# Will this change to a Trainium2 kernel pass its check?

The kernel runs 4 model parts in a row (falcon, t5enc, olmo, t5dec) on the 8 cores of one Trainium2 chip. It is written with Tile and Bass and kept as a source tree under src/, which a build step joins into one file. The check builds it, runs it in the instruction-level simulator with the race detector on, and compares the outputs with a reference. The source before the change passes.

## The change

~~~diff
--- a/src/olmo/layer.py
+++ b/src/olmo/layer.py
@@ -25,7 +25,7 @@
     def __init__(self, program, ins, out):
         super().__init__(program, ins, out, PLAN)
         self.sc, self.pr, self.pn, self.pts, self.x2ps, self.yn = {}, {}, {}, {}, {}, {}
-        self.gu, self.fs, self.gu_fresh, self.ys = {}, {}, set(), []
+        self.w, self.gu, self.fs, self.gu_fresh, self.ys = {}, {}, {}, set(), []
     def load_tables(self):
         with self.nc.allow_non_contiguous_dma(reason="rows of 128 bytes"):
             self.stream(table_loads(self), together=True, name="olmo_tables")
@@ -43,8 +43,6 @@
     def qkv(self, x):
         self.xT, self.xown = [t.rearrange("p (k t) -> p k t", t=P) for t in x.tiles], x.own
         attention_tiles(self)
-        self.gate_up = gate_up_loads(self)
-        self.stream(self.gate_up[:GATE_UP_EARLY], in_flight=IN_FLIGHT, name="olmo_gate_up")
         self.nc.scalar.preload_act_table_set("natural_log_exp_and_others")
         q0 = self.bank(0, [P, CW], F32, "q0")
         project(self, q0, "w_q", 0)
@@ -65,6 +63,8 @@
     def attention(self, fill):
         fill(0, 7)
         qk_scales(self, 6)
+        self.gate_up = gate_up_loads(self)
+        self.stream(self.gate_up[:GATE_UP_EARLY], behind=self.ex.arrived["ssq"], name="olmo_gate_up")
         for i in range(NT):
             scale_keys(self, i)
         for i in range(NT):
--- a/src/olmo/plan.py
+++ b/src/olmo/plan.py
@@ -13,10 +13,10 @@
     "mix_all0": 32, "mix_all1": 36, "y_all0": 40, "y_all1": 44.125, "y_own0": 48.25, "y_own1": 48.78125, "ssq_all": 49.5,
     **{f"{name}{i}": 66 + 4 * i + n for n, name in enumerate(TABLES) for i in range(NT)},
     "wd0": 58, "wd1": 66, "wd2": 148, "wd3": 196,
-    "sel4": 90.78125,
+    "sel4": 202,
     "ang": 163.0625, "gq": 203.5, "gk": 204, "ga": 95, "gm": 95.5,
     "wo0": 91, "wo1": 81.75, "late": 96,
-    **{f"w{name}{n}": at + 4 * j for n, at in enumerate((50, 58, 132, 140, 96, 104)) for j, name in enumerate("gu")},
+    **{f"w{name}{n}": at + 4 * j for n, at in enumerate((50, 124, 132, 140, 96, 104)) for j, name in enumerate("gu")},
     "wg6": 116, "wu6": 156,
 }
 SHELVES = ((0, 20), (74, 76))
@@ -25,7 +25,7 @@
 SLOTS = 7
 LATE_SLOTS = 2
 IN_FLIGHT = 4
-GATE_UP_EARLY = 4
+GATE_UP_EARLY = 2
 def name_slots(ex):
     for name in ("ssq", "mix0", "mix1", "y1"):
         ex.slot(name)
@@ -51,7 +51,7 @@
     angles = [Load(ang, by_tile(ins[m][:, :]), ang[:, j, :, :]) for j, m in enumerate(("cos", "sin"))]
     return [*gains, Load(s.tile("gm", [P, CW]), blocks), *angles]
 def qkv_loads(s):
-    s.w, loads = {}, []
+    loads = []
     for m in ("w_q", "w_k", "w_v"):
         src, s.w[m] = s.ins[m].rearrange("(r p i) n -> p r i n", p=P, i=2), {}
         for h in range(2):
--- a/src/schedule.py
+++ b/src/schedule.py
@@ -7,7 +7,7 @@
 from src.t5dec.layer import Decoder
 from src.t5enc.config import input_shard_spec as spec_t5enc
 from src.t5enc.layer import Encoder
-from src.t5enc.plan import LATE_SLOTS
+from src.t5enc.plan import FIRST_SLOTS, LATE_SLOTS
 LAYERS = {
     "falcon": (Falcon, spec_falcon),
     "t5enc": (Encoder, spec_t5enc),
@@ -50,13 +50,13 @@
             olmo.down_product(load_more=t5dec.load_more)
         with stage("olmo.final_rows"):
             x = olmo.final_rows(begin_next=t5dec.begin, load_more=t5dec.load_rest)
-    with t5dec.exchange(olmo.late_landings(), LATE_SLOTS_OLMO):
+    with t5dec.exchange([*olmo.late_landings(), *t5enc.first_landings()], LATE_SLOTS_OLMO + FIRST_SLOTS):
         with stage("olmo.late_rows"):
             olmo.late_rows(t5dec.ex)
         with stage("t5dec.self_attention"):
             t5dec.self_attention(x)
         with stage("t5dec.cross_attention"):
-            x2 = t5dec.cross_attention()
+            x2 = t5dec.cross_attention(t5enc.send_first)
         with stage("t5dec.feed_forward"):
             t5dec.feed_forward(x2)
 
--- a/src/t5dec/layer.py
+++ b/src/t5dec/layer.py
@@ -44,7 +44,8 @@
         self.stream(cross_loads(self), behind=self.ex.arrived[f"mem{OWN_TILES - 1}"], desc=BUSY, name="t5dec_cross")
         self.stream(hidden_loads(self, DOWN_AHEAD), desc=FREE, name="t5dec_up")
         self._project_self()
-    def cross_attention(self):
+    def cross_attention(self, send_first):
+        send_first(self.ex)
         self.ex.settle("shared")
         cross_attention(self)
         self.keep_warm(WARM_MIX2, 3)
--- a/src/t5dec/plan.py
+++ b/src/t5dec/plan.py
@@ -14,8 +14,9 @@
     "g_a_row": 84, "g_c_row": 84, "g_m_row": 84.5,
     "mix1_all": 0, "u1_all": 4, "mix2_all": 8, "u2_all": 12, "outg": 16, "hid_all": 74,
     "kT": 28, "hT": 40, "v": 44,
+    "co_sq": 92, "co_row": 92.5, "x2n": 93, "rsb3": 94, **{f"hid{n}": 94.25 + 0.25 * n for n in range(1, 5)}, "res": 95.5,
 }
-SHELVES = ((48, 58), (166, 172), (96, 104))
+SHELVES = ((48, 58), (166, 172))
 PLAN = Plan(PLACES, SHELVES, dict(units=(1, 0)))
 SLOTS = 3 + 4 + 1 + 5 + 4 + 1 + 2
 def landing_tiles(st):
--- a/src/t5enc/ffn.py
+++ b/src/t5enc/ffn.py
@@ -1,6 +1,6 @@
 from src.common.arena import flat
 from src.common.handover import rows_to_owners
-from src.common.hw import CW, P, tokens
+from src.common.hw import CW, ENG, N_CORES, P, tokens
 from src.common.order import let_sync_see
 from src.common.products import (
     accumulate, evacuate, gelu, onto_every, onto_halves, onto_tokens, plus, times, times_rows, transpose_blocks,
@@ -80,14 +80,20 @@
     transpose_blocks(e, turned, [out[:, m, :] for m in range(2)])
     evacuate(e, "act", rows[:].rearrange("t (q m) -> t m q", m=2), turned)
     rows_to_owners(e.ex, ("own", i), e.own_rows[:, i, :], rows[:], settle=group_of(i))
-    e.ex.to_rank0(("rows", i), rows_view(e, i), [(slice(0, CW), rows[:])], own=True, settle="rows")
 def store_out(e, i):
-    if i < HANDED:
-        e.arrive("out", i, [out_view(e, i)], hold=True)
     e.store(e.out[i * P : (i + 1) * P, :], flat(rows_view(e, i)))
-    if i == NT - 1:
-        return
-    seen = [rows_view(e, i)] + [out_view(e, i), hid_view(e, i)] * (i < HANDED)
+    if i < NT - 1:
+        let_sync_see(e, [rows_view(e, i)], one_by_one=True)
+def send_first_rows(e):
+    def store(lo, hi):
+        for i in range(HANDED):
+            dst = e.out[i * P : (i + 1) * P, :].rearrange("(r t) (b c) -> (t b) r c", r=N_CORES, b=N_CORES)
+            e.nc.sync.dma_start(dst, e.first_rows[:, :, i * CW : (i + 1) * CW])
+    pieces, engines = [(slice(0, HANDED * CW), flat(e.own_rows))], (ENG.Pool, ENG.SP)
+    e.ex.to_rank0("first", e.first_rows, pieces, store=store, own=True, settle="first", engines=engines)
+def await_out(e, i):
+    e.arrive("out", i, [out_view(e, i)], hold=True)
+    seen = [out_view(e, i), hid_view(e, i)]
     if i == 0:
         seen += [mix_view(e, n) for n in range(NT)] + [t[:] for t in (*e.xy, *e.ssq)]
     let_sync_see(e, seen, one_by_one=True)
--- a/src/t5enc/layer.py
+++ b/src/t5enc/layer.py
@@ -11,7 +11,9 @@
 from src.t5enc.config import (
     ATTENTION, DH, FEED_FORWARD, HANDED, HAND_OVER, LATE, LATE_ROWS, NF, NT, START,
 )
-from src.t5enc.ffn import down, ffn_unit, ffn_up, hand_out, send_hid, send_out, store_out
+from src.t5enc.ffn import (
+    await_out, down, ffn_unit, ffn_up, hand_out, send_first_rows, send_hid, send_out, store_out,
+)
 from src.t5enc.oproj import ffn_columns, ffn_row, ffn_stats, project_o, residual_t, send_xy
 from src.t5enc.plan import (
     O_BANK, PLAN, PT_BANKS, RINGS, SCRATCH, SLOTS, S_BANKS, ZONE, attention_tiles, bias_loads, down_loads,
@@ -79,6 +81,12 @@
     def store_late_rows(self):
         for i in range(HANDED, NT):
             store_out(self, i)
+    def first_landings(self):
+        return [self.tile("first_rows", [P, 8, HANDED * CW])]
+    def send_first(self, ex):
+        self.ex = ex
+        with self.nc.named_scope("t5enc.first_rows"):
+            send_first_rows(self)
     def _constants(self):
         nc = self.nc
         self.consts.make_late()
@@ -156,7 +164,7 @@
         def load(n):
             self.load_next[n](self.ex.arrived.get(("out", 1)))
         return {
-            "F": up, "G": unit, "Z": lambda i: send_hid(self, i), "D": dn, "W": lambda i: store_out(self, i), "L": load,
+            "F": up, "G": unit, "Z": lambda i: send_hid(self, i), "D": dn, "W": lambda i: await_out(self, i), "L": load,
             "I": load_down,
         }
 
--- a/src/t5enc/plan.py
+++ b/src/t5enc/plan.py
@@ -19,6 +19,7 @@
     "xyp0": 89, "xyp1": 89.5, "xyp2": 90, "sq0": 90.5, "sq1": 91, "sq2": 91.5,
     "w_o": 188, "v": 196, "xres": 199.0625, "own_rows": 204.5,
     **{f"hid{n}": 76 + 1.25 * n for n in range(N_SEND)}, **{f"outp{n}": 79.75 + 0.5 * n for n in range(N_OUT)},
+    "first_rows": 96,
     **{f"gu{n}": 81.75 + 0.5 * n for n in range(N_GU)}, **{f"gl{n}": 83.25 + 0.25 * n for n in range(N_GU)},
     **{f"rb2_{n}": 84 + 0.5 * n for n in range(2)}, **{f"sst{n}": 85 + 0.5 * n for n in range(2)},
 }
@@ -33,7 +34,8 @@
 SCRATCH = PT_O + N_PT * T * 2
 LATE_HID = (NT - 2, NT - 1)
 LATE_SLOTS = len(LATE_HID) + NT - HANDED + 3
-SLOTS = 3 * NT - len(LATE_HID) + len(SSQ_GROUPS) + 3 * HANDED + 3
+FIRST_SLOTS = 2
+SLOTS = 3 * NT - len(LATE_HID) + len(SSQ_GROUPS) + 2 * HANDED + 2
 def slots(landed):
     return flat(landed).rearrange("p (k t) -> p k t", t=P)
 def mix_view(e, i):
@@ -46,7 +48,7 @@
 def out_view(e, i):
     return view(e.scratch, OUT_O + 4096 * i, [8, CW])
 def rows_view(e, i):
-    return view(e.scratch, OUT_O + 4096 * (i if i >= HANDED else i + HANDED), [8, CW])
+    return view(e.scratch, OUT_O + 4096 * i, [8, CW])
 def ssq_group(i):
     return next(n for n, group in enumerate(SSQ_GROUPS) if i in group)
 def ssq_view(e, i):
~~~

## Review

The change moves olmo gate and up loads, t5enc first rows and several tile places. Which files make up src, so that the places and the exchange code can be found?

~~~text
$ wc -l src/*
     1 src/NAME
   206 src/build.py
    83 src/common/arena.py
    35 src/common/constants.py
   158 src/common/exchange.py
    15 src/common/handover.py
    24 src/common/hw.py
    32 src/common/norms.py
    22 src/common/order.py
   131 src/common/planner.py
    78 src/common/products.py
    75 src/common/program.py
    48 src/common/routes.py
    43 src/common/sections.py
    24 src/common/softmax.py
    52 src/common/stream.py
   115 src/falcon/attention.py
    21 src/falcon/config.py
   113 src/falcon/constants.py
    67 src/falcon/layer.py
    54 src/falcon/ln1.py
    91 src/falcon/mlp.py
    70 src/falcon/oproj.py
    32 src/falcon/output.py
    24 src/falcon/plan.py
   145 src/falcon/qkv.py
     7 src/main.py
    58 src/olmo/attention.py
    25 src/olmo/config.py
    57 src/olmo/ffn.py
    42 src/olmo/final.py
   179 src/olmo/layer.py
    46 src/olmo/oproj.py
    90 src/olmo/plan.py
    46 src/olmo/qkv.py
    61 src/schedule.py
    38 src/t5dec/config.py
    97 src/t5dec/cross_attention.py
    69 src/t5dec/ffn.py
    75 src/t5dec/layer.py
    48 src/t5dec/memory.py
    52 src/t5dec/plan.py
    42 src/t5dec/project.py
   110 src/t5dec/self_attention.py
    46 src/t5enc/attention.py
    37 src/t5enc/config.py
    93 src/t5enc/ffn.py
   161 src/t5enc/layer.py
    49 src/t5enc/oproj.py
   103 src/t5enc/plan.py
    42 src/t5enc/qkv.py
  3432 total
~~~

The listing gave 51 files, with src/common/exchange.py holding 158 lines, and the change leans on exchange slots, arrivals and settle groups. How does src/common/exchange.py allot slots?

~~~text
$ cat -n src/common/exchange.py | sed -n '1,80p'
1	from contextlib import contextmanager
2	from concourse import bass
3	from src.common.arena import flat
4	from src.common.hw import ENG, N_CORES, WHOLE_CHIP
5	from src.common.routes import arms, engines_to, mask_of
6	COLUMNS = dict(repeat="R p f -> S p R f")
7	ROWS = dict(repeat="R p f -> S (R p) f")
8	SPREAD = dict(repeat="R (i j) f -> S (R i) (j f)", sizes={"i": 16, "j": 8})
9	TO_OWNERS = dict(rearrange="R (S t) c -> S (t R) c")
10	class Group:
11	    def __init__(self, slot):
12	        self.slot, self.due, self.sources = slot, [0] * N_CORES, [[] for _ in range(N_CORES)]
13	class Exchange:
14	    def __init__(self, tc, cc, number):
15	        self.tc, self.nc, self.cc, self.number = tc, tc.nc, cc, number
16	        self._free, self._slots, self._groups, self._due = iter(cc.sems), {}, {}, {}
17	        self.arrived = {}
18	    def slot(self, name):
19	        if name not in self._slots:
20	            self._slots[name] = next(self._free)
21	        return self._slots[name]
22	    def share(self, name, other):
23	        self._slots[name] = self._slots[other]
24	    def _owe(self, name, counts):
25	        due = self._due.setdefault(name, [0] * N_CORES)
26	        for rank, count in counts:
27	            due[rank] += count
28	    def _group(self, name):
29	        if name not in self._groups:
30	            self._groups[name] = Group(self.slot(("settle", name)))
31	        return self._groups[name]
32	    def _key(self, name):
33	        return f"sent{self.number}" + ("" if name is None else f".{name}")
34	    def covered(self, inst, name=None):
35	        reason = "the arrivals cover this core's own block"
36	        self.tc.declare_no_dep(inst.ins, group=self._key(name), reason=reason)
37	        return inst
38	    def broadcast(self, name, dst, src, *, settle=None, **pattern):
39	        group = self._group(settle) if settle else None
40	        count = self.cc.remote_dma_broadcast_einops(
41	            dst, src, remote_sem=self.slot(name), local_sem=group and group.slot, **pattern
42	        )
43	        self._owe(name, [(rank, count) for rank in range(N_CORES)])
44	        for rank in range(N_CORES) if group else ():
45	            group.due[rank] += self.nc.gpsimd.remote_dma_broadcast_local_sem_inc
46	            group.sources[rank].append(src)
47	        for key in (self._key(None), self._key(name)):
48	            self.tc.add_to_no_dep_group(key, self.cc.last_trigger.ins)
49	    def gather(self, name, dst, src, *, settle=None, **pattern):
50	        self.broadcast(name, dst, src, settle=settle, **pattern)
51	        self.arrive(name, [dst])
52	    def _post(self, arm, name, moves, group):
53	        to = [[(*arm.to(rank, engines), dst) for rank, dst in dsts] for engines, _, dsts in moves]
54	        local = group and group.slot
55	        if len(moves) == 1 and len(to[0]) == 1:
56	            (engines, src, _), [[(pnc, rid, dst)]] = moves[0], to
57	            return self.cc.remote_dma(
58	                dst, src, remote_sem=self.slot(name), local_sem=local, pid=pnc, routing_id=rid,
59	                dma_engine_mask=mask_of(engines),
60	            )
61	        return self.cc.remote_dma_fused(
62	            [
63	                bass.RemoteDMATransfer(
64	                    dma_engine_mask=mask_of(engines), srcs=[src],
65	                    dsts=[bass.Dst(dst, rid=rid, pnc=pnc, write_sem=self.slot(name).sem) for pnc, rid, dst in dsts],
66	                )
67	                for (engines, src, _), dsts in zip(moves, to)
68	            ],
69	            local_sem=local,
70	        )
71	    def send(self, name, plan, *, settle=None, apart=False):
72	        group = self._group(settle) if settle else None
73	        plans = [plan(rank) for rank in range(N_CORES)]
74	        for rank, moves in enumerate(plans):
75	            used = [e for lane, _, _ in moves for e in lane]
76	            assert len(used) == len({*used}), (rank, used)
77	            for lane, src, dsts in moves:
78	                self._owe(name, [(to, len(lane)) for to, _ in dsts])
79	                if group:
80	                    group.due[rank] += len(lane)
~~~

The second half of src/common/exchange.py likely holds the sends and to_rank0. How do lines 81 to 158 send, settle and engage rank 0?

~~~text
$ cat -n src/common/exchange.py | sed -n '81,158p'
81	                    group.sources[rank].append(src)
82	        for arm in arms(self.tc):
83	            if plans[arm.rank]:
84	                sent = self._post(arm, name, plans[arm.rank], group)
85	                if apart:
86	                    self.tc.declare_no_dep(sent.ins, group=self._key(None), reason="it shares no bytes with them")
87	    def deliver(self, name, plan, tiles, **how):
88	        self.send(name, plan, **how)
89	        self.arrive(name, tiles)
90	    @property
91	    def last_send(self):
92	        return self.cc.last_trigger
93	    def arrive(self, name, tiles, *, rank=None, hold=False):
94	        due = self._due[name]
95	        if rank is None:
96	            assert len({*due}) == 1 and due[0], (name, due)
97	        count = due[rank or 0]
98	        marker = self.cc.wait_inc(self.slot(name), count, acquire=[t[:] for t in tiles], block_collective=hold)
99	        if rank is None:
100	            del self._due[name]
101	        self.arrived[name] = marker
102	        return marker
103	    def settle(self, name):
104	        group = self._groups[name]
105	        due, sources = group.due, group.sources
106	        group.due, group.sources = [0] * N_CORES, [[] for _ in range(N_CORES)]
107	        if len({*due}) == 1:
108	            every = []
109	            for ap in (ap for one in sources for ap in one):
110	                if not any(ap is one for one in every):
111	                    every.append(ap)
112	            if due[0]:
113	                self.cc.wait_inc(group.slot, due[0], acquire_for_writing=every, block_collective=True)
114	            return
115	        for arm in arms(self.tc):
116	            if due[arm.rank]:
117	                self.cc.wait_inc(
118	                    group.slot, due[arm.rank], acquire_for_writing=sources[arm.rank], block_collective=True
119	                )
120	    def to_rank0(
121	        self, name, tile, pieces, cuts=((0, N_CORES),), *, store=None, own=False, lanes=None, settle=None,
122	        engines=(ENG.Pool,), last=True,
123	    ):
124	        slot_of = {rank: (name, n) for n, (lo, hi) in enumerate(cuts) for rank in range(lo, hi)}
125	        lanes = lanes or [engines_to(rank, 0) for rank in range(N_CORES)]
126	        group = self._group(settle) if settle else None
127	        senders = range(0 if own else 1, N_CORES)
128	        for rank in senders:
129	            self._owe(slot_of[rank], [(0, len(pieces) * len(lanes[rank]))])
130	            for _, src in pieces if group else ():
131	                group.due[rank] += len(lanes[rank])
132	                group.sources[rank].append(src)
133	        for arm in arms(self.tc, engines):
134	            for cols, src in pieces if arm.rank in senders else ():
135	                move = (lanes[arm.rank], src, [(0, tile[:, arm.rank, cols])])
136	                self._post(arm, slot_of[arm.rank], [move], group)
137	            for n, (lo, hi) in enumerate(cuts) if arm.rank == 0 and last else ():
138	                if any(self._due.get((name, n), ())):
139	                    self.arrive((name, n), [tile[:, lo:hi, :]], rank=0)
140	                if store:
141	                    store(lo, hi)
142	        for n in range(len(cuts)) if last else ():
143	            self._due.pop((name, n), None)
144	    def close(self):
145	        for name in self._groups:
146	            self.settle(name)
147	        assert not self._due, f"never awaited: {self._due}"
148	        assert next(self._free, None) is None, "more slots than names"
149	@contextmanager
150	def opened(program, slots, landings):
151	    tc = program.tc
152	    program.blocks += 1
153	    with tc.collective(replica_groups=WHOLE_CHIP, sems=slots, shared_outs=[t[:] for t in landings]) as cc:
154	        ex = Exchange(tc, cc, program.blocks)
155	        yield ex
156	        ex.close()
157	def gather_slots(ex, name, dst, src, settle=None):
158	    ex.gather(name, flat(dst), flat(src), settle=settle, **SPREAD)
~~~

Slots come from an iterator that close requires to be exactly exhausted, and to_rank0 places the arrive of rank 0 in that rank's arm, before the store. Exchange lines 120 to 143 show that to_rank0 keeps one slot per cut name that has senders and, when settle is given, one settle group. How does src/t5enc/plan.py place tiles, count SLOTS and cut the scratch into views?

~~~text
$ cat -n src/t5enc/plan.py | sed -n '1,80p'
1	from concourse import bass
2	from src.common.arena import KB, Plan, flat, view
3	from src.common.hw import CW, D, F32, KD, P
4	from src.common.stream import Load, by_partition
5	from src.t5enc.config import DH, FC, HANDED, HEADS, NB, NF, NT, STRIP, T
6	N_SN, N_PB, N_PT = 2, 4, 8
7	N_XY = 3
8	N_GU = 3
9	N_SEND = 3
10	SSQ_GROUPS = ((0,), (1,), (2, 3), (4, 5))
11	N_OUT = 4
12	PLACES = {
13	    **{f"xy{i}": 32 + 4 * i for i in range(NT)},
14	    "w_k": 92, "w_q": 100, "w_v": 108, "w_d": 96, "ssq_in0": 92, "ssq_in1": 92.5, "ssq_in2": 93, "ssq_in3": 94,
15	    "zone": 116, "late_zone": 140.03125, "scratch": 164,
16	    "w_u": 0, "kt": 20, "qt": 23, "rb": 26, "xs": 29, "w_g": 56,
17	    **{f"bias{h}": 76 + 2.75 * h for h in range(HEADS)},
18	    "junk": 87, "mixq0": 87, "mixq1": 87.5, "mixt0": 88, "mixt1": 88.5,
19	    "xyp0": 89, "xyp1": 89.5, "xyp2": 90, "sq0": 90.5, "sq1": 91, "sq2": 91.5,
20	    "w_o": 188, "v": 196, "xres": 199.0625, "own_rows": 204.5,
21	    **{f"hid{n}": 76 + 1.25 * n for n in range(N_SEND)}, **{f"outp{n}": 79.75 + 0.5 * n for n in range(N_OUT)},
22	    **{f"gu{n}": 81.75 + 0.5 * n for n in range(N_GU)}, **{f"gl{n}": 83.25 + 0.25 * n for n in range(N_GU)},
23	    **{f"rb2_{n}": 84 + 0.5 * n for n in range(2)}, **{f"sst{n}": 85 + 0.5 * n for n in range(2)},
24	}
25	SHELVES = ((202.0625, 203.5),)
26	PLAN = Plan(PLACES, SHELVES)
27	RINGS = dict(start=(3, 4, 5, 6, 7, 0, 1, 2), attention=(3,), hand_over=(4, 5, 6, 7, 3), feed_forward=range(8))
28	PT_BANKS, O_BANK, S_BANKS = (0, 1), 2, (4, 6)
29	ZONE, LATE_ZONE, HID, XYRAW_O = 24 * KB + 32, 23 * KB, 10 * KB, 20 * KB
30	SN_O = OUT_O = 0
31	PB_O = SN_O + N_SN * T * 4
32	PT_O = PB_O + N_PB * T * 2
33	SCRATCH = PT_O + N_PT * T * 2
34	LATE_HID = (NT - 2, NT - 1)
35	LATE_SLOTS = len(LATE_HID) + NT - HANDED + 3
36	SLOTS = 3 * NT - len(LATE_HID) + len(SSQ_GROUPS) + 3 * HANDED + 3
37	def slots(landed):
38	    return flat(landed).rearrange("p (k t) -> p k t", t=P)
39	def mix_view(e, i):
40	    zone, at = (e.late_zone, HID * i) if i < 2 else (e.zone, 4 * KB * (i - 2))
41	    return view(zone, at, [8, 2 * P])
42	def xy_view(e, i):
43	    return e.xy[i][:].rearrange("p (r c) -> p r c", r=8)
44	def hid_view(e, i):
45	    return view(e.zone if i // 2 % 2 else e.late_zone, HID * (i % 2), [8, NF * P])
46	def out_view(e, i):
47	    return view(e.scratch, OUT_O + 4096 * i, [8, CW])
48	def rows_view(e, i):
49	    return view(e.scratch, OUT_O + 4096 * (i if i >= HANDED else i + HANDED), [8, CW])
50	def ssq_group(i):
51	    return next(n for n, group in enumerate(SSQ_GROUPS) if i in group)
52	def ssq_view(e, i):
53	    n = ssq_group(i)
54	    view = e.ssq[n][:].rearrange("p (r k c) -> p r k c", r=8, c=32)
55	    return view[:, :, SSQ_GROUPS[n].index(i), :]
56	def first_tiles(e):
57	    e.w_qkv = e.tiles(("w_q", "w_k", "w_v"), [P, KD, CW])
58	    e.tile("g_a", [P, KD])
59	    e.tile("g_m", [P, 2])
60	def attention_tiles(e):
61	    e.make(dict(zone=[ZONE // 2], late_zone=[LATE_ZONE // 2], scratch=[SCRATCH // 2]))
62	    e.xt, e.xyraw = view(e.zone, 0, [KD, T]), view(e.late_zone, XYRAW_O, [2, T])
63	    e.bias = e.numbered("bias", HEADS, [P, STRIP])
64	    e.make(dict(
65	        junk=[D], xs=[NT, CW], qt=[2, T], kt=[2, T], v=[NT, HEADS, DH + 1], xres=[2, T], w_o=[KD, CW], w_g=[KD, FC],
66	        w_u=[KD, FC], flip=[P], split=[2 * NT], split2=[2 * NT],
67	    ))
68	    e.make(dict(
69	        rb=[T], g_af=[KD], ssx=[NT], rstd=[NT], ssq2=[8 * NT], rstd2=[NT], nmax=[2 * 2 * NT],
70	        rinv=[NT * HEADS],
71	    ), F32)
72	    e.ssqcol = e.numbered("ssqcol", 2, [P, 32])
73	    e.ssqrow = [e.tile(f"ssqrow{n}", [P, 32 * len(group)]) for n, group in enumerate(SSQ_GROUPS)]
74	def exchange_tiles(e):
75	    e.xy = e.numbered("xy", NT, [P, 16 * P])
76	    e.ssq = [e.tile(f"ssq_in{n}", [P, 8 * 32 * len(group)]) for n, group in enumerate(SSQ_GROUPS)]
77	    e.mixq, e.mixt = e.numbered("mixq", 2, [P, CW]), e.numbered("mixt", 2, [P, 2 * P])
78	    e.xyp, e.sq = e.numbered("xyp", N_XY, [P, 2 * P]), e.numbered("sq", N_XY, [P, 2 * P])
79	    e.tile("w_d", [P, 8 * NF, CW])
80	    e.gu, e.gl = e.numbered("gu", N_GU, [P, 2 * P]), e.numbered("gl", N_GU, [P, P])
~~~

Those lines showed own_rows at 204.5. How do src/olmo/plan.py places, shelves, loads and slot names lie, with sel4 now at 202?

~~~text
$ cat -n src/olmo/plan.py | sed -n '1,80p'
1	from concourse import bass
2	from src.common.arena import Plan, flat, view
3	from src.common.constants import mark, zero_one
4	from src.common.hw import ALU, CW, D, F32, KD, N_CORES, P
5	from src.common.stream import Load, by_tile, on_all, weight
6	from src.olmo.config import F, FT, H, NT, T, YW
7	TABLES = ("ca_q", "sa_q", "ca_k", "sa_k")
8	PLACES = {
9	    "w_q0": 20, "w_q1": 24, "w_k0": 28, "w_k1": 188, "w_v0": 192, "w_v1": 196,
10	    "prob0": 20, "prob1": 21, "qh0": 23, "kh0": 23.5, "qh1": 24, "kh1": 24.5,
11	    "x2T": 20, **{f"hT{m}": 28 + m / 2 for m in range(FT)}, "yn0": 188, "yn1": 192,
12	    **{f"part{i}_{n}": 188 + 4 * i + n for i in range(NT) for n in range(4)},
13	    "mix_all0": 32, "mix_all1": 36, "y_all0": 40, "y_all1": 44.125, "y_own0": 48.25, "y_own1": 48.78125, "ssq_all": 49.5,
14	    **{f"{name}{i}": 66 + 4 * i + n for n, name in enumerate(TABLES) for i in range(NT)},
15	    "wd0": 58, "wd1": 66, "wd2": 148, "wd3": 196,
16	    "sel4": 90.78125,
17	    "ang": 163.0625, "gq": 203.5, "gk": 204, "ga": 95, "gm": 95.5,
18	    "wo0": 91, "wo1": 81.75, "late": 96,
19	    **{f"w{name}{n}": at + 4 * j for n, at in enumerate((50, 58, 132, 140, 96, 104)) for j, name in enumerate("gu")},
20	    "wg6": 116, "wu6": 156,
21	}
22	SHELVES = ((0, 20), (74, 76))
23	PLAN = Plan(PLACES, SHELVES)
24	BEHIND = {"y0": "ssq", "part0": "mix0", "part1": "mix1", "x": "ssq"}
25	SLOTS = 7
26	LATE_SLOTS = 2
27	IN_FLIGHT = 4
28	GATE_UP_EARLY = 4
29	def name_slots(ex):
30	    for name in ("ssq", "mix0", "mix1", "y1"):
31	        ex.slot(name)
32	    for name, before in BEHIND.items():
33	        ex.share(name, before)
34	def landing_tiles(s):
35	    s.lands(s.tile("ssq_all", [4 * N_CORES, P], F32))
36	    s.mix_all = s.lands(*s.numbered("mix_all", NT, [P, N_CORES, H, P]))
37	    s.y_all = s.lands(*s.numbered("y_all", NT, [P, N_CORES, YW], F32))
38	    s.y_own = s.lands(*s.numbered("y_own", NT, [P, YW], F32))
39	    s.part_all0 = view(flat(s.y_all[0]), 0, [N_CORES, CW])
40	    s.part_all1 = [view(flat(s.y_all[1]), 1024 * n, [512]) for n in range(4)]
41	    s.x_next, s.rows1 = flat(s.mix_all[0]), flat(s.mix_all[1], keep=2)
42	def attention_tiles(s):
43	    s.make(dict(stat=[4], rsc=[4]), F32)
44	    s.make(dict(qT=[H, T], kT=[H, T]))
45	    s.v, s.sm = s.numbered("v", NT, [P, CW]), s.numbered("sm", NT, [P, 8], F32)
46	    s.qr, s.kr = s.numbered("qr", NT, [P, CW], F32), s.numbered("kr", NT, [P, CW], F32)
47	def table_loads(s):
48	    ins, ang = s.ins, s.tile("ang", [P, 2, NT, 64])
49	    gains = [on_all(s.tile(name, [P, CW]), ins[m][:]) for name, m in (("gq", "g_qn"), ("gk", "g_kn"), ("ga", "g_a2"))]
50	    blocks = bass.AP(ins["g_m2"], 0, [[0, P // N_CORES], [CW, N_CORES], [1, CW]])
51	    angles = [Load(ang, by_tile(ins[m][:, :]), ang[:, j, :, :]) for j, m in enumerate(("cos", "sin"))]
52	    return [*gains, Load(s.tile("gm", [P, CW]), blocks), *angles]
53	def qkv_loads(s):
54	    s.w, loads = {}, []
55	    for m in ("w_q", "w_k", "w_v"):
56	        src, s.w[m] = s.ins[m].rearrange("(r p i) n -> p r i n", p=P, i=2), {}
57	        for h in range(2):
58	            t = s.tile(f"{m}{h}", [P, 4, 2, CW])
59	            loads.append(Load(t, src[:, 4 * h : 4 * h + 4, :, :]))
60	            s.w[m] |= {8 * h + 2 * r + i: t[:, r, i, :] for r in range(4) for i in range(2)}
61	    return loads
62	def o_loads(s):
63	    return [weight(s, f"wo{n}", [P, KD // 2, CW], "w_o", by_tile, cut) for n, cut in enumerate((slice(0, 8), slice(8, 16)))]
64	def gate_up_loads(s):
65	    s.wgu, s.wgu_tile, loads = {}, {}, []
66	    views = [s.ins[m].rearrange("(r p i) n -> p r i n", p=P, i=2) for m in ("w_gate", "w_up")]
67	    cuts = (0, 1, 2, 3, 4, 5, 6, 8)
68	    for lo, hi in zip(cuts, cuts[1:]):
69	        for j in range(2):
70	            t = s.tile(f"w{'gu'[j]}{lo}", [P, hi - lo, 2, F])
71	            loads.append(Load(t, views[j][:, lo:hi, :, :]))
72	            for r in range(lo, hi):
73	                s.wgu[j, r], s.wgu_tile[j, r] = t[:, r - lo, :, :], t
74	    return loads
75	def down_loads(s):
76	    s.wd = s.numbered("wd", 4, [P, 2, D])
77	    src = by_tile(s.ins["w_down"][:, :])
78	    return [Load(s.wd[q], src[:, 2 * q : 2 * q + 2, :]) for q in range(4)]
79	def make_matrices(s):
80	    each = [dict(base=-4 * r, pattern=[[-1, 4]], step=1) for r in range(N_CORES)]
~~~

Olmo places its tile late at 96 (line 18), the same place that the change gives first_rows in the plan of t5enc. How does src/t5dec/plan.py place its tiles, so that first_rows at 96 and the moved tiles at 92 can be compared?

~~~text
$ cat -n src/t5dec/plan.py | sed -n '1,52p'
1	from src.common.arena import Plan
2	from src.common.hw import CW, D, F32, KD, N_CORES, P
3	from src.common.stream import Load, as_row, weight
4	from src.t5dec.config import FL, HALF, KF, OWN_TILES, RT, S, T
5	PLACES = {
6	    "wq": 104, "wk": 112, "wv": 120, "wck": 128,
7	    "wg0": 104, "wu0": 109, "wg1": 114, "wu1": 119, **{f"cs_p{n}": 124 + 2 * n for n in range(4)},
8	    "cs_pT0": 132, "cs_pT1": 134,
9	    "wcv": 20, "wo": 87, "wcq": 58, "wco": 66, "wd4": 87, "wd5": 89.5, "cs_pT2": 60, "cs_pT3": 62,
10	    **{f"memT{n}": 172 + 4 * n for n in range(RT)}, "wd6": 172, "wd7": 174.5,
11	    **{f"{name}{n}": 177.5 + 0.5 * (3 * n + i) for n in range(5) for i, name in enumerate(("gs", "gl", "us"))},
12	    **{f"mem{n}": 136 + 4 * n for n in range(OWN_TILES)}, "wg2": 136, "wu2": 141, "wg3": 146, "wu3": 151,
13	    **{f"wd{n}": 156 + 2.5 * n for n in range(4)},
14	    "g_a_row": 84, "g_c_row": 84, "g_m_row": 84.5,
15	    "mix1_all": 0, "u1_all": 4, "mix2_all": 8, "u2_all": 12, "outg": 16, "hid_all": 74,
16	    "kT": 28, "hT": 40, "v": 44,
17	}
18	SHELVES = ((48, 58), (166, 172), (96, 104))
19	PLAN = Plan(PLACES, SHELVES, dict(units=(1, 0)))
20	SLOTS = 3 + 4 + 1 + 5 + 4 + 1 + 2
21	def landing_tiles(st):
22	    slots = [KD, T]
23	    st.make(dict(mix1_all=slots, u1_all=slots, u2_all=slots, mix2_all=[2, KD, HALF], hid_all=[KF, T]))
24	    st.tiles(("rows1", "rows2"), [N_CORES, T], F32)
25	    st.arriving = st.lands(st.mix1_all, st.u1_all, st.u2_all, st.mix2_all, st.hid_all, st.rows1, st.rows2)
26	    st.lands(*st.memT[OWN_TILES:], st.tile("outg", [P, N_CORES, CW]))
27	def attention_tiles(st):
28	    st.memT = st.numbered("memT", RT, [P, KD, P])
29	    st.make(dict(xs=[CW], kT=[2, S], v=[RT, CW]))
30	def row(st, name, n):
31	    return [as_row(st.tile(f"{name}_row", [1, n]), st.ins[name][:])]
32	def square(st, name):
33	    return [weight(st, name, [P, KD, CW], name[0] + "_" + name[1:])]
34	def memory(st, n):
35	    return [Load(st.tile(f"mem{n}", [P, D]), st.ins["mem"][P * n : P * n + P, :])]
36	def gate_up(st, n):
37	    cut = slice(4 * n, 4 * n + 4)
38	    parts = (("wg", "w_gate"), ("wu", "w_up"))
39	    return [weight(st, f"{t}{n}", [P, 4, FL], src, cut=cut) for t, src in parts]
40	def down(st, parts):
41	    return [weight(st, f"wd{n}", [P, 5, CW], "w_down", cut=slice(5 * n, 5 * n + 5)) for n in parts]
42	def first_loads(st):
43	    return row(st, "g_a", D) + memory(st, 0) + square(st, "wck") + memory(st, 1)
44	def projection_loads(st):
45	    return square(st, "wq") + square(st, "wk")
46	def more_loads(st):
47	    loads = square(st, "wv") + memory(st, 2) + row(st, "g_c", CW) + row(st, "g_m", CW) + square(st, "wcv")
48	    return loads + memory(st, 3) + square(st, "wo")
49	def cross_loads(st):
50	    return square(st, "wcq") + gate_up(st, 0) + gate_up(st, 1)
51	def hidden_loads(st, down_ahead):
52	    return square(st, "wco") + gate_up(st, 2) + gate_up(st, 3) + down(st, down_ahead)
~~~

The olmo layer in the change moves the creation of gate and up tiles behind qkv and streams two loads behind the ssq arrival. What do the lines of src/olmo/layer.py around these phases do with slots, tiles and streams?

~~~text
$ cat -n src/olmo/layer.py | sed -n '22,101p'
22	    negated_sines, project, project_rotate, rope_tables, rotate, send_statistics, sum_squares,
23	)
24	class Olmo(Layer):
25	    def __init__(self, program, ins, out):
26	        super().__init__(program, ins, out, PLAN)
27	        self.sc, self.pr, self.pn, self.pts, self.x2ps, self.yn = {}, {}, {}, {}, {}, {}
28	        self.gu, self.fs, self.gu_fresh, self.ys = {}, {}, set(), []
29	    def load_tables(self):
30	        with self.nc.allow_non_contiguous_dma(reason="rows of 128 bytes"):
31	            self.stream(table_loads(self), together=True, name="olmo_tables")
32	    def early(self):
33	        def attention(behind):
34	            self.stream(qkv_loads(self), behind=behind, name="olmo_qkv")
35	        return attention, lambda _: make_matrices(self), lambda _: self.stream(o_loads(self), name="olmo_o")
36	    @contextmanager
37	    def exchange(self, also, slots):
38	        landing_tiles(self)
39	        self.lands(*also)
40	        with self.block(SLOTS + slots):
41	            name_slots(self.ex)
42	            yield
43	    def qkv(self, x):
44	        self.xT, self.xown = [t.rearrange("p (k t) -> p k t", t=P) for t in x.tiles], x.own
45	        attention_tiles(self)
46	        self.gate_up = gate_up_loads(self)
47	        self.stream(self.gate_up[:GATE_UP_EARLY], in_flight=IN_FLIGHT, name="olmo_gate_up")
48	        self.nc.scalar.preload_act_table_set("natural_log_exp_and_others")
49	        q0 = self.bank(0, [P, CW], F32, "q0")
50	        project(self, q0, "w_q", 0)
51	        negated_sines(self)
52	        v = self.vps = [self.bank(4 + i, [P, CW], F32, f"v{i}") for i in range(NT)]
53	        sum_squares(self, q0, 0, 0)
54	        for i in range(NT):
55	            rope_tables(self, i, "q", self.gq[:])
56	            rope_tables(self, i, "k", self.gk[:])
57	        rotate(self, q0, "q", 0, self.qr[0])
58	        project_rotate(self, 1, 0, 2)
59	        project_rotate(self, 0, 1, 1)
60	        project_rotate(self, 1, 1, 3)
61	        project(self, v[0], "w_v", 0, range(0, 4))
62	        send_statistics(self, 6)
63	        project(self, v[0], "w_v", 0, range(4, KD))
64	        evacuate(self, "act", self.v[0][:], v[0][:])
65	    def attention(self, fill):
66	        fill(0, 7)
67	        qk_scales(self, 6)
68	        for i in range(NT):
69	            scale_keys(self, i)
70	        for i in range(NT):
71	            scale_queries(self, i)
72	        open_scores(self, 0, (2, 3))
73	        project(self, self.vps[1], "w_v", 1, range(0, 5))
74	        heads_T(self, self.kh0, self.kT, 0, 0, "dve")
75	        heads_T(self, self.qh0, self.qT, 0, 1, "act")
76	        heads_T(self, self.kh1, self.kT, 1, 4, "dve")
77	        heads_T(self, self.qh1, self.qT, 1, 7, "act")
78	        scores(self, 0)
79	        open_scores(self, 1, (6, 0))
80	        scores(self, 1)
81	        row_max(self, 0, 0)
82	        row_max(self, 0, 1)
83	        exponents(self, 0, 0)
84	        exponents(self, 0, 1)
85	        row_max(self, 1, 0)
86	        project(self, self.vps[1], "w_v", 1, range(5, 11))
87	        self.keep_warm(1, 1)
88	        normalize(self, 0, 0)
89	        normalize(self, 0, 1)
90	        exponents(self, 1, 0)
91	        row_max(self, 1, 1)
92	        exponents(self, 1, 1)
93	        probs_T(self, 0, (4, 1))
94	        mix_heads(self, 0, (2, 3))
95	        project(self, self.vps[1], "w_v", 1, range(11, KD))
96	        evacuate(self, "act", self.v[1][:], self.vps[1][:])
97	        self.tile("x2T", [P, KD, T])
98	        self.keep_warm(1, 0)
99	        normalize(self, 1, 0)
100	        normalize(self, 1, 1)
101	        probs_T(self, 1, (4, 5))
~~~

What do the rest of the olmo layer, with its streaming of the remaining gate and up loads and late rows, do?

~~~text
$ cat -n src/olmo/layer.py | sed -n '101,179p'
101	        probs_T(self, 1, (4, 5))
102	        mix_heads(self, 1, (6, 7))
103	        make_late_matrices(self)
104	    def output_projection(self, fill):
105	        x_part(self, 0, (0, 1))
106	        fill(1, 6)
107	        fill(2, 7)
108	        o_project(self, 0, (4, 5))
109	        o_project(self, 1, (4, 5))
110	        x_part(self, 1, (6, 7))
111	        fill(3, 5)
112	        fill(4, 5)
113	        loads = [*self.gate_up[GATE_UP_EARLY:], *down_loads(self)]
114	        self.stream(loads, behind=self.ex.arrived["y0"], in_flight=IN_FLIGHT, name="olmo_down")
115	        keep_warm_in(self, self.x2ps[1, 0][:], 3)
116	    def hidden(self, store_late, load_next):
117	        y_norm(self, 0)
118	        y_parts(self, 0, (2, 3))
119	        store_late()
120	        early, late = range(0, 4), range(4, 8)
121	        gate_up_open(self, early)
122	        gate_up(self, early, range(0, 2), slice(0, P))
123	        y_norm(self, 1)
124	        y_parts(self, 1, (4, 5))
125	        gate_up(self, early, range(0, 2), slice(P, T))
126	        gate_up_open(self, late)
127	        gate_up(self, late, range(0, 2))
128	        gate_up(self, range(0, 8), range(2, 14))
129	        load_next()
130	        self.nc.scalar.preload_act_table_set("silu_and_others")
131	        finish_hidden(self, range(14, KD))
132	        for i in range(NT):
133	            self.ex.broadcast("yown", self.y_own[i][:], self.ys[i][:], settle="part", **TO_OWNERS)
134	        self.ex.arrive("yown", self.y_own, hold=True)
135	    def down_product(self, load_more):
136	        self.nc.scalar.preload_act_table_set("natural_log_exp_and_others")
137	        self.tile("late", [P, 4, CW], F32)
138	        self.part = [self.tiles([f"part{i}_{n}" for n in range(4)], [P, 512]) for i in range(NT)]
139	        down_late_last(self, 0, (0, 1, 2), (0, 1, 2))
140	        for n in range(4):
141	            if n == 3:
142	                down(self, 0, n, (n,))
143	            send_partials(self, 0, n, "part0")
144	        load_more(self.ex.last_send)
145	        self.ex.arrive("part0", [self.part_all0])
146	        down(self, 1, 0, (5,))
147	        send_partials(self, 1, 0, "part1")
148	        own_rows(self, 4)
149	        down(self, 1, 1, (6,))
150	        send_partials(self, 1, 1, "part1")
151	        down(self, 1, 2, (7, 2))
152	        send_partials(self, 1, 2, "part1")
153	        self.ex.arrive("part1", self.part_all1[:3])
154	        for part in range(2):
155	            down(self, 1, 3, (5, 3), part)
156	            send_partials(self, 1, 3, "part13", slice(part * CW, (part + 1) * CW))
157	        self.ex.arrive("part13", self.part_all1[3:])
158	    def final_rows(self, begin_next, load_more):
159	        begin_next(0)
160	        y0 = self.bank(2, [P, CW], F32, "y0")
161	        add_partials(self, y0)
162	        square_rows(self, y0[:], 0)
163	        rows0 = self.tile("rows0", [P, CW])
164	        norm_and_add(self, 0, 0, rows0[:])
165	        rows_to_all(self.ex, "x", self.x_next, rows0[:])
166	        load_more(self.ex.last_send)
167	        self.ex.settle("part")
168	        self.store(self.out[0:P, :], self.x_next)
169	        begin_next(1)
170	        fo = self.bank(3, [P, CW], F32, "fo")
171	        fold_partials(self, fo)
172	        square_rows(self, fo[:], 1)
173	        norm_and_add(self, 1, 4, self.rows1[:, 0, :])
174	        return Handed([self.x_next], arrival=self.ex.arrived["x"])
175	    def late_landings(self):
176	        return [self.rows1]
177	    def late_rows(self, ex):
178	        self.ex = ex
179	        rows_to_rank0(self)
~~~

Layer lines 137 to 177 showed late created at line 137 and late_landings returning rows1, which lies in mix_all1 at 36, so first_rows does not meet that landing; late itself stays at 96. The t5enc plan counts slots from HANDED and NT, which stand with the phase step strings in src/t5enc/config.py. What are HANDED, NT and the order of steps H, W, L in each phase?

~~~text
$ cat -n src/t5enc/config.py | sed -n '1,37p'
1	from src.common.hw import ALL8, N_CORES, P
2	T, FF = 768, 5120
3	NT = T // P
4	HEADS, DH = 4, 64
5	FC = FF // N_CORES
6	NF = FC // P
7	EPS = 1e-6
8	NB = 2 * T - 1
9	STRIP = T + (NT - 1) * P
10	HANDED = 2
11	def input_shard_spec():
12	    return {
13	        "w_q": (None, ALL8),
14	        "w_k": (None, ALL8),
15	        "w_v": (None, ALL8),
16	        "pos_bias": (ALL8, None),
17	        "w_o": (None, ALL8),
18	        "g_m": (ALL8,),
19	        "w_gate": (None, ALL8),
20	        "w_up": (None, ALL8),
21	        "w_down": (None, ALL8),
22	    }
23	START = """
24	    T0 U0 T1 U1 T2 K0 K1 R0 E0 R1 U2 E1 T3 K2 R2 E2 U3 T4 K3 R3 U4 E3 T5 K4 R4 K5 E4 U5 R5 E5 Q0 V0
25	"""
26	ATTENTION = """
27	    S0 Q2 S1 Q1 P0 V5 S2 V1 P1 V4 S3 V3 P2 S4 V2 P3 S5 A0 Q3 A1 N0 P4 M0 A2 P5 S6 Q4 S7 A3 N1
28	    Q5 P6 M1 S8 A4 Y0 P7 A5 S9 N2 O0 P8 A6 X0 S10 H1 A7 M2 N3 P9 S11 O1
29	"""
30	HAND_OVER = """
31	    A8 M3 A9 N4 P10 Y3 P11 X1 M4 A10 A11 F0.0 N5 O2 O3 M5
32	"""
33	FEED_FORWARD = """
34	    F0.1 X2 F0.2 F0.3 X3 O4 O5 X4 F0.4 X5 I0 Z0 G1 Z1 G2 Z2 L1 G3 Z3 D0 D1 W0 W1 L0 G4
35	"""
36	LATE = "Z4 G5 Z5 D2 L2"
37	LATE_ROWS = ((4, 0, 256), (5, 0, 128), (3, 0, 128), (5, 128, 256), (3, 128, 256))
~~~

The change puts sel4 at 202, inside xres of t5enc and inside wd3 of olmo at 196. Where is sel4 read and who calls that reader, and who reads xres and own rows?

~~~text
$ grep -rnE 'sums_over_ranks|scale_of|y_norm|square_rows|rank_sums|qk_scales|send_sums|xres|def store|own_rows|row_scale' src
src/common/program.py:69:    def store(self, dst, src):
src/common/norms.py:28:def send_sums(layer, name, ps, row, landing, settle=None):
src/common/norms.py:31:def sums_over_ranks(layer, bank, landed, ones):
src/t5dec/project.py:2:from src.common.norms import inv_sqrt, send_sums, sums_over_ranks
src/t5dec/project.py:28:    send_sums(st, to, ps, st.tile(f"{name}_row", [1, T], F32), rows)
src/t5dec/project.py:31:    st.ex.covered(sums_over_ranks(st, ps[:], rows[:], st.consts.ones8[0:N_CORES, :]))
src/t5dec/ffn.py:66:    def store(lo, hi):
src/olmo/layer.py:8:    exponents, heads_T, mix_heads, normalize, open_scores, probs_T, qk_scales, row_max, scale_keys, scale_queries,
src/olmo/layer.py:14:    add_partials, fold_partials, norm_and_add, own_rows, rows_to_rank0, send_partials, square_rows,
src/olmo/layer.py:16:from src.olmo.oproj import o_project, x_part, y_norm, y_parts
src/olmo/layer.py:67:        qk_scales(self, 6)
src/olmo/layer.py:117:        y_norm(self, 0)
src/olmo/layer.py:123:        y_norm(self, 1)
src/olmo/layer.py:148:        own_rows(self, 4)
src/olmo/layer.py:162:        square_rows(self, y0[:], 0)
src/olmo/layer.py:172:        square_rows(self, fo[:], 1)
src/olmo/final.py:19:def own_rows(s, bank):
src/olmo/final.py:27:def square_rows(s, y, i):
src/olmo/final.py:37:    def store(lo, hi):
src/olmo/attention.py:5:from src.common.norms import inv_sqrt_on_act, sums_over_ranks
src/olmo/attention.py:8:def qk_scales(s, bank):
src/olmo/attention.py:10:    sums_over_ranks(s, ps[:], s.ssq_all[:], s.sel4[:])
src/olmo/qkv.py:2:from src.common.norms import send_sums, square_sums
src/olmo/qkv.py:46:    send_sums(s, "ssq", ps, s.tile("statT", [4, P], F32), s.ssq_all, settle="part")
src/olmo/oproj.py:28:def y_norm(s, i):
src/falcon/output.py:24:    def store():
src/t5enc/layer.py:50:        self.lands(*self.xy, *self.ssq, self.own_rows)
src/t5enc/layer.py:66:        return Handed([out_view(self, i) for i in range(HANDED)], own=self.own_rows)
src/t5enc/layer.py:79:    def store_late_rows(self):
src/t5enc/plan.py:20:    "w_o": 188, "v": 196, "xres": 199.0625, "own_rows": 204.5,
src/t5enc/plan.py:65:        junk=[D], xs=[NT, CW], qt=[2, T], kt=[2, T], v=[NT, HEADS, DH + 1], xres=[2, T], w_o=[KD, CW], w_g=[KD, FC],
src/t5enc/plan.py:84:    e.tile("own_rows", [P, HANDED, CW])
src/t5enc/ffn.py:82:    rows_to_owners(e.ex, ("own", i), e.own_rows[:, i, :], rows[:], settle=group_of(i))
src/t5enc/ffn.py:84:def store_out(e, i):
src/t5enc/oproj.py:10:    out = e.xres[:, :, i * P : (i + 3) * P].rearrange("p m (k t) -> p m k t", t=P)
src/t5enc/oproj.py:17:    plus(e, xy, two_halves(bank), e.xres[:, :, tokens(i)])
~~~

The reader of sel4 is attention.py line 10, in qk_scales, before the stream of wd3 at layer line 114. The change puts rsb3 at 94, hid1 at 94.5 and res at 95.5: what shapes and orders do src/t5dec/ffn.py and its store give?

~~~text
$ cat -n src/t5dec/ffn.py | sed -n '1,69p'
1	from src.common.arena import flat
2	from src.common.exchange import gather_slots
3	from src.common.hw import CW, ENG, F32, KD, P, tokens
4	from src.common.norms import column_to_rows
5	from src.common.order import let_sync_see
6	from src.common.products import gelu, plus, times
7	from src.t5dec.config import T
8	from src.t5dec.project import token_inv_rms
9	def slots_part(t, n):
10	    return t[:, 8 * n : 8 * n + 8, :]
11	def ffn_banks(st, banks, last_up):
12	    st.ffps = [st.bank(bank, [P, 2, T], name=f"ffps{n}") for n, bank in enumerate(banks)]
13	    st.ffup4 = st.bank(last_up, [P, T], name="ffup4")
14	def ffn_part(st, n, which):
15	    return st.ffup4[:] if (n, which) == (4, 1) else st.ffps[n][:, which, :]
16	def ffn_matmuls(st, n, slots):
17	    for which, name in enumerate(("wg", "wu")):
18	        for k in slots:
19	            w = st.t[f"{name}{k // 4}"][:].rearrange("p k (q n) -> p k n q", n=5)
20	            first = k == 0 and (which == 0 or n == 4)
21	            last = k == KD - 1 and (which == 1 or n == 4)
22	            u = st.u2_all[:, 8 * (k % 2) + k // 2, :]
23	            st.products(ffn_part(st, n, which), [(w[:, k % 4, n, :], u)], first=first, last=last)
24	def ffn_hidden(st, n, rsb):
25	    gs, gl, us = (st.tile(f"{name}{n}", [P, T], F32) for name in ("gs", "gl", "us"))
26	    hid = st.tile(f"hid{n}", [P, T])
27	    times(st, gs[:], ffn_part(st, n, 0), rsb[:])
28	    gelu(st, gl[:], gs[:])
29	    up, other = (gl[:], ffn_part(st, n, 1)) if n == 4 else (ffn_part(st, n, 1), gl[:])
30	    times(st, us[:], up, rsb[:])
31	    times(st, hid[:], other, us[:])
32	    return hid
33	def hidden_tiles(st):
34	    ffn_banks(st, (2, 4, 5, 6, 7), last_up=3)
35	    even, odd = list(range(0, KD, 2)), list(range(1, KD, 2))
36	    ffn_matmuls(st, 0, even)
37	    ffn_matmuls(st, 1, even)
38	    rs3 = token_inv_rms(st, "rs3", st.rows2, 0)
39	    ffn_matmuls(st, 0, odd)
40	    ps, rsb = st.bank(1, [P, T], name="rsb3_ps"), st.tile("rsb3", [P, T], F32)
41	    column_to_rows(st, ps[:], [rs3[:]], st.consts.identf[:], rsb[:])
42	    for n in range(5):
43	        if n == 1:
44	            ffn_matmuls(st, n, odd)
45	        elif n > 1:
46	            ffn_matmuls(st, n, even + odd)
47	        gather_slots(st.ex, f"h{n}", slots_part(st.hid_all, n), ffn_hidden(st, n, rsb))
48	def down_matmuls(st, n, ps):
49	    order = [(s, h) for s in range(8) for h in range(2)]
50	    if n == 4:
51	        order.sort(key=lambda sh: sh[1])
52	    for s, h in order:
53	        k = 5 * s + n
54	        pair = [(st.hid_all[:, 8 * n + s, :], st.t[f"wd{k // 5}"][:, k % 5, tokens(h)])]
55	        st.products(ps[h][:], pair, first=n == 0 and s == 0, last=n == 4 and s == 7)
56	def output(st, x2n):
57	    ps = [st.bank(h, [P, P], name=f"dps{h}") for h in range(2)]
58	    for n in range(5):
59	        down_matmuls(st, n, ps)
60	    weights = [st.t[f"{name}{n}"] for name, parts in (("wg", 4), ("wu", 4), ("wd", 8)) for n in range(parts)]
61	    let_sync_see(st, [t[:] for t in (*weights, *st.arriving, st.wcv, st.wco)])
62	    res = st.tile("res", [P, 2 * P])
63	    halves = [tokens(h) for h in range(2)]
64	    for h, cols in enumerate(halves):
65	        plus(st, res[:, cols], ps[h][:], x2n[:, cols])
66	    def store(lo, hi):
67	        st.nc.sync.dma_start(out=st.out[:, lo * CW : hi * CW], in_=flat(st.outg[:, lo:hi, :]))
68	    pieces = [(cols, res[:, cols]) for cols in halves]
69	    st.ex.to_rank0("out", st.outg, pieces, ((0, 4), (4, 8)), store=store, own=True, engines=(ENG.Pool, ENG.SP))
~~~

The shapes showed rsb3 94 to 94.5, hid1 to hid4 from 94.5 to 95.5 and res to 96, so none meets first_rows at 96. The olmo final code sends rows1 to rank 0 in rows_to_rank0, called at layer line 179. Does src/olmo/final.py use the Pool and SP engines and the same store pattern, and who reads late there?

~~~text
$ cat -n src/olmo/final.py | sed -n '1,42p'
1	from src.common.arena import view
2	from src.common.hw import CW, D, ENG, F32, N_CORES, P
3	from src.common.norms import inv_sqrt_on_act, square_sums
4	from src.common.products import scaled_plus, times
5	from src.olmo.config import EPS, NT, TOK, YC, YW
6	def send_partials(s, i, n, name, cols=slice(0, 512)):
7	    part = s.part[i][n][:, cols]
8	    if i:
9	        s.ex.broadcast(name, s.part_all1[n][:, cols], part, settle="part", rearrange="R (S t) f -> S (R t) f")
10	        return
11	    for b in (2 * n, 2 * n + 1):
12	        block = part[:, (b - 2 * n) * CW : (b - 2 * n + 1) * CW]
13	        s.ex.broadcast(name, s.part_all0[b::8, :, :], block, settle="part", rearrange="R (S t) c -> S t R c")
14	def add_partials(s, ps):
15	    s.products(ps[:], ((s.consts.ident[:], s.part_all0[:, r, :]) for r in range(N_CORES)))
16	def fold_partials(s, ps):
17	    blocks = lambda b: s.part_all1[b // 2][:, b % 2 * CW : (b % 2 + 1) * CW]
18	    s.products(ps[:], ((s.fold[:, 8 - b : 8 - b + P], blocks(b)) for b in range(8)))
19	def own_rows(s, bank):
20	    ps, ss = s.bank(bank, [P, NT], F32, "oss"), s.tile("oss", [P, NT], F32)
21	    for i in range(NT):
22	        pairs = ((s.blk[:], s.y_own[i][:, c : c + 1]) for c in range(YC, YW))
23	        s.products(ps[:, i : i + 1], pairs, first=i == 0, last=i == NT - 1)
24	    inv_sqrt_on_act(s, ss[:], ps[:], 1.0 / D, EPS)
25	    for i in range(NT):
26	        scaled_plus(s, s.late[:, i, :], view(s.y_own[i], 0, [CW]), ss[:, i : i + 1], s.xown[:, i, :])
27	def square_rows(s, y, i):
28	    st = s.fs[i] = s.tile(f"fs{i}", [P, 2], F32)
29	    square_sums(s, st[:, 0:1], y, s.tile("junk", [P, CW])[:])
30	    times(s, s.late[:, 2 + i, :], y, s.gm[:])
31	def norm_and_add(s, i, bank, out):
32	    st, tot = s.fs[i], s.bank(bank, [P, 1], F32, "ft")
33	    s.products(tot[:], [(s.blk[:], st[:, 0:1])])
34	    inv_sqrt_on_act(s, st[:, 1:2], tot[:], 1.0 / D, EPS)
35	    scaled_plus(s, out, s.late[:, 2 + i, :], st[:, 1:2], s.late[:, i, :])
36	def rows_to_rank0(s):
37	    def store(lo, hi):
38	        at = P + lo * TOK
39	        dst = s.out[at : at + (hi - lo) * TOK, :].rearrange("(r t) (b c) -> (t b) r c", t=TOK, b=8)
40	        s.nc.sync.dma_start(dst, s.rows1[:, lo:hi, :])
41	    pieces, cuts = [(slice(0, CW), s.rows1[:, 0, :])], ((0, 1), (1, 4), (4, 8))
42	    s.ex.to_rank0("rows", s.rows1, pieces, cuts, store=store, engines=(ENG.Pool, ENG.SP))
~~~

Final.py sends rows1 with the Pool and SP engines and a store on the sync queue, and norm_and_add reads late; the lines of Layer.tile that would set the first_rows attribute were not shown. Does the changed kernel pass the check?

## Verdict

1. The change delays the first rows of t5enc to the t5dec exchange, moves the early olmo loads behind ssq and moves several tiles.
2. Slots: t5enc loses two rows slots and settle rows (SLOTS 3*HANDED+3 to 2*HANDED+2); t5dec gains ("first",0) and settle first, which is FIRST_SLOTS 2, so exchange.py line 148 holds.
3. Places: rsb3 94 to 94.5, hid1 to hid4 94.5 to 95.5, res to 96. first_rows fills 96 to 104, where late was read by norm_and_add before that exchange opens.
4. own_rows at 204.5 lies above gk and memT, which ends at 204 for RT 8, so its bytes survive.
5. sel4 lies at 202: xres is read before L1, and qk_scales reads sel4 before wd3 is streamed.
6. wg1 and wu1 at 124 to 132 lie on the end of hid 2 and on hid 3; their stream follows fill(4), as wg2 did.
7. On rank 0 the sync engine waits for rows all ranks send at the same point; in rows_to_rank0 it waits likewise, for ranks 1 to 7.
8. Heaviest risk: library ordering of the landing at 96 and of the sync arm, unread and open; likely sound by the like of rows1 and outg.

Forecast: passes.

## The check

~~~text
tile_stack_falcon_t5_olmo_t5dec_b.py: 49 modules, 3294 lines
Relative error of output 0 in the simulator: 4.741e-03
Relative error of output 1 in the simulator: 6.352e-03
Relative error of output 2 in the simulator: 7.200e-03
Relative error of output 3 in the simulator: 8.167e-03
1 passed
~~~

## What the pass rests on

The changed kernel passed with 1 passed printed. wg1 and wu1 at 124 now lie in zone, whose hid 3 is read by fills 2 and 4 and by let_sync_see on the sync engine. Where does lib describe keepalive_nop and the release of a tile slot?

~~~text
$ grep -rnE 'def keepalive_nop|waiting for tile slot|def tile_critical|last use|released? (when|after|once|by)|overlap.*(releas|slot)|slot.*releas' lib/concourse
(library or docs, not printed)
~~~

The order of the early stream against fills 1 to 4 is the point in question. What do lines 60 to 120 of the changed layer hold around the two gate and up streams?

~~~text
$ cat -n src/olmo/layer.py | sed -n '60,120p'
60	        send_statistics(self, 6)
61	        project(self, v[0], "w_v", 0, range(4, KD))
62	        evacuate(self, "act", self.v[0][:], v[0][:])
63	    def attention(self, fill):
64	        fill(0, 7)
65	        qk_scales(self, 6)
66	        self.gate_up = gate_up_loads(self)
67	        self.stream(self.gate_up[:GATE_UP_EARLY], behind=self.ex.arrived["ssq"], name="olmo_gate_up")
68	        for i in range(NT):
69	            scale_keys(self, i)
70	        for i in range(NT):
71	            scale_queries(self, i)
72	        open_scores(self, 0, (2, 3))
73	        project(self, self.vps[1], "w_v", 1, range(0, 5))
74	        heads_T(self, self.kh0, self.kT, 0, 0, "dve")
75	        heads_T(self, self.qh0, self.qT, 0, 1, "act")
76	        heads_T(self, self.kh1, self.kT, 1, 4, "dve")
77	        heads_T(self, self.qh1, self.qT, 1, 7, "act")
78	        scores(self, 0)
79	        open_scores(self, 1, (6, 0))
80	        scores(self, 1)
81	        row_max(self, 0, 0)
82	        row_max(self, 0, 1)
83	        exponents(self, 0, 0)
84	        exponents(self, 0, 1)
85	        row_max(self, 1, 0)
86	        project(self, self.vps[1], "w_v", 1, range(5, 11))
87	        self.keep_warm(1, 1)
88	        normalize(self, 0, 0)
89	        normalize(self, 0, 1)
90	        exponents(self, 1, 0)
91	        row_max(self, 1, 1)
92	        exponents(self, 1, 1)
93	        probs_T(self, 0, (4, 1))
94	        mix_heads(self, 0, (2, 3))
95	        project(self, self.vps[1], "w_v", 1, range(11, KD))
96	        evacuate(self, "act", self.v[1][:], self.vps[1][:])
97	        self.tile("x2T", [P, KD, T])
98	        self.keep_warm(1, 0)
99	        normalize(self, 1, 0)
100	        normalize(self, 1, 1)
101	        probs_T(self, 1, (4, 5))
102	        mix_heads(self, 1, (6, 7))
103	        make_late_matrices(self)
104	    def output_projection(self, fill):
105	        x_part(self, 0, (0, 1))
106	        fill(1, 6)
107	        fill(2, 7)
108	        o_project(self, 0, (4, 5))
109	        o_project(self, 1, (4, 5))
110	        x_part(self, 1, (6, 7))
111	        fill(3, 5)
112	        fill(4, 5)
113	        loads = [*self.gate_up[GATE_UP_EARLY:], *down_loads(self)]
114	        self.stream(loads, behind=self.ex.arrived["y0"], in_flight=IN_FLIGHT, name="olmo_down")
115	        keep_warm_in(self, self.x2ps[1, 0][:], 3)
116	    def hidden(self, store_late, load_next):
117	        y_norm(self, 0)
118	        y_parts(self, 0, (2, 3))
119	        store_late()
120	        early, late = range(0, 4), range(4, 8)
~~~

Lines 67 and 107 to 114 place the early stream before fills 2 and 4 and the second stream behind fill 4; the grep pointed to tile_rust.pyi line 849. Does the critical section keep its engine in emission order?

~~~text
$ cat -n lib/concourse/tile_rust.pyi | sed -n '845,915p'
(library or docs, not printed)
~~~

The same grep pointed to tile_scheduler_rust.pyi line 25 for slot waits and the releaser. Does the scheduler take each engine's instructions in emission order, or may a later one overtake one that waits for a slot?

~~~text
$ cat -n lib/concourse/tile_scheduler_rust.pyi | sed -n '1,80p'
(library or docs, not printed)
~~~

The stub lines do not show whether a later instruction may overtake a section that waits for a slot, so that point stays open. Does streaming wg1 and wu1 before fills 2 and 4 stop the build?

GATE_UP_EARLY = 2 keeps wg1 and wu1, now at 124 to 132, out of the section of layer line 67 and puts them into the stream of line 114, behind fill(4). Their bytes are those of zone, whose hid 3 is read by the products of fills 2 and 4 and by let_sync_see on the sync engine. With 4, the early section on the sync engine should wait for the release of zone, while that release needs the keepalive of the same engine, emitted later, so Tile's scheduler should find a deadlock on the slot.

~~~diff
--- a/src/olmo/plan.py
+++ b/src/olmo/plan.py
@@ -25,7 +25,7 @@
 SLOTS = 7
 LATE_SLOTS = 2
 IN_FLIGHT = 4
-GATE_UP_EARLY = 2
+GATE_UP_EARLY = 4
 def name_slots(ex):
     for name in ("ssq", "mix0", "mix1", "y1"):
         ex.slot(name)
~~~

Likely a deadlock at the build: the section olmo_gate_up should wait on the sync engine for the slot of zone, and the keepalive of hid_view 2 and 3 behind it is likely never reached.

~~~text
tile_stack_falcon_t5_olmo_t5dec_b.py: 49 modules, 3294 lines
E   concourse.bass_interp.DeadlockException: Deadlock detected!
E   Tile wg1_17030 (needed by I-24573, InstRemoteWaitInc from src/common/stream.py:40) is waiting for a slot of tag 'offset=126976 bytes=4096 bufs=1 align_bytes=32' of pool 'arena' (bufs=1); live tiles on the bytes of that tag's free slots: zone_13123.
E   If tiles on the same bytes must be live at the same time, give one of them other bytes, for example with offset= or a larger ring window.
Core 0 deadlocked waiting for tile slot wg1_17030 (space=SB, bytes=524288, tag=Some("offset=126976 bytes=4096 bufs=1 align_bytes=32_arena_95")) in I-24573
(cores stuck: [0]; every core's waits and its program are in check.log)
1 failed
~~~

## Why

The change moves wg1 and wu1 in src/olmo/plan.py to 124 and 128, inside the bytes of the t5enc tile zone, and lowers GATE_UP_EARLY from 4 to 2. Their loads thereby leave the section olmo_gate_up and join the stream olmo_down, emitted in src/olmo/layer.py after fill(4). The changed kernel passed; with GATE_UP_EARLY put back to 4, Tile's scheduler reported a deadlock at the build, with wg1 waiting for a slot at offset 126976 while zone was live. The runs do not isolate which later use kept zone live, nor do they test first_rows, sel4 or the slot counts on their own. In these runs, gate and up loads into zone's bytes held when emitted after fill(4), and failed when wg1 and wu1, placed there, were emitted before fill(1).

Read before the verdict: src/common/exchange.py:1-80, src/common/exchange.py:81-158, src/t5enc/plan.py:1-80, src/olmo/plan.py:1-80, src/t5dec/plan.py:1-52, src/olmo/layer.py:22-101, src/olmo/layer.py:101-179, src/t5enc/config.py:1-37, src/t5dec/ffn.py:1-69, src/olmo/final.py:1-42.
